# Will this change to a Trainium2 kernel pass its check?

The kernel runs 3 model parts in a row (fnetb, mingru, cerebras) on the 8 cores of one Trainium2 chip. It is written with Tile and Bass and kept as a source tree under src/, which a build step joins into one file. The check builds it, runs it in the instruction-level simulator with the race detector on, and compares the outputs with a reference. The source before the change passes.

## The change

~~~diff
--- a/src/cerebras/keys.py
+++ b/src/cerebras/keys.py
@@ -11,11 +11,9 @@
             i, part = divmod(self.n, 3)
             w, at = c.stream.use(f"key{i}"), 4 + self.n % 4
             bank = ring.take(c, at)
-            for q in (0, 1):
-                for s in (0, 1):
-                    to = bank[:, 256 * q : 256 * q + 256].rearrange("p (f s n) -> p s f n", f=2, s=2)[:, s]
-                    lhsT = w[:, 2 * part + q, 128 * s : 128 * s + 128]
-                    ins = c.PE.matmul(to, lhsT=lhsT, rhs=c.mem["ident"][:].rearrange("p (f n) -> p f n", f=2), start=True, stop=True)
+            for s in range(4):
+                to = bank[:].rearrange("p (f s n) -> p s f n", f=4, s=4)[:, s]
+                ins = c.PE.matmul(to, lhsT=w[:, part, 128 * s : 128 * s + 128], rhs=c.mem["ident"][:].rearrange("p (f n) -> p f n", f=4), start=True, stop=True)
             v = c.pe.by(ins)
             c.holds(c.pe, bank, c.mem["ident"], c.stream.by_name[f"key{i}"].tensor)
             if part == 2:
--- a/src/cerebras/mix.py
+++ b/src/cerebras/mix.py
@@ -10,10 +10,10 @@
     c, mem, out = core, core.mem, core.bank[1]
     wait(c.PE, c.dve, ready)
     waits(c.PE, [t.now for t in c.cached])
-    for q in range(96):
-        for s in (0, 1):
-            lhsT, rhs = mem["values"][:, q, 128 * s : 128 * s + 128], mem["weights_t"][:, s, 2 * q : 2 * q + 2]
-            ins = c.PE.matmul(out[:, 2 * q : 2 * q + 2], lhsT=lhsT, rhs=rhs, start=False, stop=q == 95 and s == 1, skip_group_check=True)
+    for q in range(48):
+        for s in range(4):
+            lhsT, rhs = mem["values"][:, q, 128 * s : 128 * s + 128], mem["weights_t"][:, s, 4 * q : 4 * q + 4]
+            ins = c.PE.matmul(out[:, 4 * q : 4 * q + 4], lhsT=lhsT, rhs=rhs, start=False, stop=q == 47 and s == 3, skip_group_check=True)
     wait(c.DVE, c.pe, c.pe.by(ins))
     v = c.dve.by(c.DVE.tensor_copy(mem["mix_t"][:], out[:, 0:192]))
     c.holds(c.pe, *c.names("new_v", "spread", "values", "weights_t"), out)
--- a/src/cerebras/plan.py
+++ b/src/cerebras/plan.py
@@ -1,27 +1,27 @@
 from src.common.arena import BF, F32
 TENSORS = {
     "v_bias": ("const", 5440, (1, 384), BF), "o_bias": ("const", 6208, (1, 192), BF), "ones32": ("const", 6592, (128, 1), F32),
-    "parity": ("const", 6624, (128, 192), BF),
-    "flipped_keys": ("keys", 0, (128, 192, 128), BF), "values": ("values", 0, (128, 96, 256), BF),
+    "quarter": ("const", 6624, (128, 192), BF),
+    "flipped_keys": ("keys", 0, (128, 192, 128), BF), "values": ("values", 0, (128, 48, 512), BF),
     "row_in": ("act", 16896, (64, 768), BF), "rows_in": ("act", 23040, (64, 768), BF), "stat_in": ("act", 39584, (64, 8), F32),
-    "raw_in": ("act", 39616, (64, 12), F32), "all_mix": ("act", 25728, (128, 8, 192), BF),
+    "raw_in": ("act", 39616, (64, 12), F32), "all_mix": ("act", 6144, (128, 8, 192), BF),
     "all_x": ("act", 18432, (128, 8, 102), F32), "x_sent": ("act", 29600, (128, 102), F32), "h_t": ("act", 3072, (128, 12, 64), BF), "q_t": ("act", 4608, (128, 192), BF),
-    "k_t": ("act", 4992, (128, 192), BF), "qk": ("act", 5376, (128, 192), F32), "new_v": ("act", 24576, (64, 384), BF),
-    "spread": ("act", 25344, (64, 3, 64), BF), "scores": ("act", 0, (128, 192), F32), "weights": ("act", 768, (64, 384), F32),
-    "twice": ("act", 23040, (64, 3, 2, 128), BF), "weights_t": ("act", 37728, (128, 2, 192), BF), "mix_t": ("act", 38496, (128, 192), BF),
+    "k_t": ("act", 4992, (128, 192), BF), "qk": ("act", 5376, (128, 192), F32), "new_v": ("act", 36608, (64, 384), BF),
+    "spread": ("act", 37376, (64, 3, 64), BF), "scores": ("act", 0, (128, 192), F32), "weights": ("act", 768, (64, 384), F32),
+    "fourfold": ("act", 23040, (64, 3, 4, 128), BF), "weights_t": ("act", 34656, (128, 4, 192), BF), "mix_t": ("act", 36192, (128, 192), BF),
     "x_own": ("act", 28800, (128, 192), F32), "end_bias": ("act", 30368, (1, 192), BF),
     "x_slice": ("act", 30752, (128, 192), BF), "peak": ("act", 31136, (64, 16), F32), "y_own": ("act", 31200, (128, 192), BF),
     "wide_rows": ("act", 31584, (128, 1536), BF), "h2_t": ("act", 0, (128, 12, 128), BF), "hidden3": ("act", 3072, (128, 6, 128), BF),
     **{f"all_hidden{n}": ("act", 6144 + 4096 * n, (128, 8, 256), BF) for n in range(3)}, "all_y": ("act", 0, (128, 8, 192), BF),
 }
-def two_by_two(source):
-    return source.rearrange("b h s e -> (b h s e)").rearrange("(q p x) -> p q x", p=128, x=256)
+def by_fours(source):
+    return source.rearrange("b h s e -> (b h s e)").rearrange("(q p x) -> p q x", p=128, x=512)
 def keys(ins, first, last):
-    source = two_by_two(ins["cerebras_k_past"])
-    return [(f"key{i}", source[:, 6 * i : 6 * i + 6, :], (128, 6, 256), 2) for i in range(first, last)]
+    source = by_fours(ins["cerebras_k_past"])
+    return [(f"key{i}", source[:, 3 * i : 3 * i + 3, :], (128, 3, 512), 2) for i in range(first, last)]
 def values(ins, tensor, first, last, key):
-    source = two_by_two(ins["cerebras_v_past"])
-    return [(f"value{i}", source[:, 6 * i : 6 * i + 6, :], tensor, tensor[:, 6 * i : 6 * i + 6, :], key) for i in range(first, last)]
+    source = by_fours(ins["cerebras_v_past"])
+    return [(f"value{i}", source[:, 3 * i : 3 * i + 3, :], tensor, tensor[:, 3 * i : 3 * i + 3, :], key) for i in range(first, last)]
 def heads(ins):
     fours = lambda name: ins[name].rearrange("(k c p) d -> k p c d", p=128, c=4)
     return [(f"c{n}{k}", fours(f"cerebras_w_{n}")[k], (128, 4, 384), 2) for n in "qkv" for k in range(3)]
--- a/src/cerebras/prepare.py
+++ b/src/cerebras/prepare.py
@@ -2,10 +2,11 @@
 def build(core):
     c, V, mem = core, core.DVE, core.mem
     V.memset(mem["ones32"][:], 1.0)
-    v = c.dve.by(V.memset(mem["parity"][:], 0.0))
+    v = c.dve.by(V.memset(mem["quarter"][:], 0.0))
     wait(V, c.dve, v)
-    on = mem["parity"][:].rearrange("p (q f) -> p q f", f=2)
-    V.memset(on[0:64, :, 0], 1.0)
-    c.dve.by(V.memset(on[64:128, :, 1], 1.0))
-    c.holds(c.dve, *c.names("ones32", "parity"))
+    on = mem["quarter"][:].rearrange("p (q f) -> p q f", f=4)
+    for f in range(4):
+        ins = V.memset(on[32 * f : 32 * f + 32, :, f], 1.0)
+    c.dve.by(ins)
+    c.holds(c.dve, *c.names("ones32", "quarter"))
 
--- a/src/cerebras/weights.py
+++ b/src/cerebras/weights.py
@@ -15,10 +15,10 @@
     r, w = softmax.exponentials(c, c.bank[3][0:64, 0:384], c.bank[2][0:64, 0:3], mem["weights"], peak, ready, SCALE)
     wait(c.DVE, c.dve, r)
     wait(c.ACT, c.dve, r)
-    out, source = mem["twice"], mem["weights"][:].rearrange("p (i s n) -> p i s n", i=3, s=2)
+    out, source = mem["fourfold"], mem["weights"][:].rearrange("p (i s n) -> p i s n", i=3, s=4)
     for i in range(3):
-        to = out[:, i].rearrange("p s (f n) -> p s f n", f=2)
-        inp = source[:, i].unsqueeze(2).broadcast_to([64, 2, 2, 64])
+        to = out[:, i].rearrange("p s (f n) -> p s f n", f=4)
+        inp = source[:, i].unsqueeze(2).broadcast_to([64, 4, 4, 32])
         if i == 2:
             a = c.act.by(c.ACT.activation(to, inp, COPY, scale=peak[:, 6 + i : 7 + i]))
         else:
@@ -34,14 +34,16 @@
     c, mem = core, core.mem
     wait(c.PE, c.dve, d)
     wait(c.PE, c.act, a)
-    for s in (0, 1):
-        for i in range(3):
-            to = c.bank[0][:, 192 * s : 192 * s + 192].rearrange("p (b h) -> p h b", h=3)[:, i]
-            ins = c.PE.matmul(to, lhsT=mem["twice"][:, i, s, :], rhs=mem["ident"][0:64, 0:64], start=True, stop=True)
-    wait(c.DVE, c.pe, c.pe.by(ins))
-    mask = mem["parity"][:].unsqueeze(1).broadcast_to([128, 2, 192])
-    v = c.dve.by(c.DVE.tensor_tensor(mem["weights_t"][:], c.bank[0][:, 0:384].rearrange("p (s f) -> p s f", s=2), mask, op=A.mult))
-    c.holds(c.pe, *c.names("twice", "ident"), c.bank[0])
-    c.holds(c.dve, *c.names("weights_t", "parity"), c.bank[0])
+    mask = mem["quarter"][:].unsqueeze(1).broadcast_to([128, 2, 192])
+    for half, bank in enumerate((c.bank[0], c.bank[3])):
+        for s in (0, 1):
+            for i in range(3):
+                to = bank[:, 192 * s : 192 * s + 192].rearrange("p (b h) -> p h b", h=3)[:, i]
+                ins = c.PE.matmul(to, lhsT=mem["fourfold"][:, i, 2 * half + s, :], rhs=mem["ident"][0:64, 0:64], start=True, stop=True)
+        wait(c.DVE, c.pe, c.pe.by(ins))
+        out = mem["weights_t"][:, 2 * half : 2 * half + 2, :]
+        v = c.dve.by(c.DVE.tensor_tensor(out, bank[:, 0:384].rearrange("p (s f) -> p s f", s=2), mask, op=A.mult))
+    c.holds(c.pe, *c.names("fourfold", "ident"), c.bank[0], c.bank[3])
+    c.holds(c.dve, *c.names("weights_t", "quarter"), c.bank[0], c.bank[3])
     return v
 
~~~

## Review

The diff moves all_mix, new_v, spread and weights_t in src/cerebras/plan.py and adds a second use of bank[3], beside that of the softmax, to src/cerebras/weights.py. Where in src/ are these names, mix_t, values and bank[3] used, so that the readers and writers of the moved bytes can be opened?

~~~text
$ grep -rnE 'all_mix|new_v|"spread"|weights_t|mix_t|twice|parity|bank\[3\]|"weights"|"values"|two_by_two' src
src/common/arena.py:3:REGION = {"const": (0, 7168), "keys": (7168, 49152), "values": (56320, 49152), "ring": (105472, 67584), "act": (173056, 39744)}
src/fnetb/plan.py:4:    "cos_t": ("values", 0, (128, 2, 1024), BF), "sin_t": ("values", 4096, (128, 2, 1024), BF), "x_cols": ("values", 8192, (128, 8, 384), BF),
src/fnetb/plan.py:5:    "angles": ("values", 14336, (128, 8, 512), BF), "x_rows": ("values", LATER, (128, 768), BF), "mixed": ("values", LATER + 3072, (128, 3, 512), BF),
src/fnetb/plan.py:6:    "gain_rows": ("values", LATER + 6144, (128, 768), BF), "bias_rows": ("values", LATER + 7680, (128, 768), BF),
src/fnetb/plan.py:7:    "wide": ("values", LATER + 9216, (128, 768), F32), "gain_row": ("act", 23040, (1, 768), BF), "bias_row": ("act", 24576, (1, 768), BF),
src/plan.py:14:    ins, values = core.ins, core.mem["values"]
src/mingru/plan.py:4:    "state": ("values", LATER, (128, 6, 256), F32), "product": ("values", LATER + 6144, (128, 6, 256), F32),
src/mingru/plan.py:5:    "decay": ("values", LATER + 12288, (128, 4, 128), F32), "drop": ("values", LATER + 14336, (128, 4, 128), F32),
src/mingru/plan.py:6:    "feed": ("values", LATER + 16384, (128, 4, 128), F32), "side": ("values", LATER + 18432, (128, 6, 256), BF),
src/mingru/plan.py:7:    "last": ("values", LATER + 22528, (128, 2, 12), F32),
src/mingru/plan.py:8:    "step": ("values", LATER + 22624, (128, 12), F32), "carries": ("values", LATER + 23072, (128, 4, 12), F32),
src/mingru/plan.py:9:    "carry": ("values", LATER + 23264, (128, 2, 6), F32), "step_t": ("act", 35680, (12, 128), F32), "steps_t": ("act", 31584, (12, 8, 128), F32), "opened": ("act", 3072, (128, 2, 256), BF),
src/cerebras/mix.py:8:        c.PE.matmul(to, lhsT=mem["new_v"][:, 128 * i : 128 * i + 128], rhs=mem["spread"][:, i, :], start=i == 0, stop=False, skip_group_check=True)
src/cerebras/mix.py:15:            lhsT, rhs = mem["values"][:, q, 128 * s : 128 * s + 128], mem["weights_t"][:, s, 2 * q : 2 * q + 2]
src/cerebras/mix.py:18:    v = c.dve.by(c.DVE.tensor_copy(mem["mix_t"][:], out[:, 0:192]))
src/cerebras/mix.py:19:    c.holds(c.pe, *c.names("new_v", "spread", "values", "weights_t"), out)
src/cerebras/mix.py:20:    c.holds(c.dve, mem["mix_t"], out)
src/cerebras/mix.py:26:    c.links.gather(c.links.mix, mem["all_mix"][:], mem["mix_t"][:])
src/cerebras/mix.py:27:    c.holds(c.pool, mem["mix_t"], mem["all_mix"])
src/cerebras/plan.py:4:    "parity": ("const", 6624, (128, 192), BF),
src/cerebras/plan.py:5:    "flipped_keys": ("keys", 0, (128, 192, 128), BF), "values": ("values", 0, (128, 96, 256), BF),
src/cerebras/plan.py:7:    "raw_in": ("act", 39616, (64, 12), F32), "all_mix": ("act", 25728, (128, 8, 192), BF),
src/cerebras/plan.py:9:    "k_t": ("act", 4992, (128, 192), BF), "qk": ("act", 5376, (128, 192), F32), "new_v": ("act", 24576, (64, 384), BF),
src/cerebras/plan.py:10:    "spread": ("act", 25344, (64, 3, 64), BF), "scores": ("act", 0, (128, 192), F32), "weights": ("act", 768, (64, 384), F32),
src/cerebras/plan.py:11:    "twice": ("act", 23040, (64, 3, 2, 128), BF), "weights_t": ("act", 37728, (128, 2, 192), BF), "mix_t": ("act", 38496, (128, 192), BF),
src/cerebras/plan.py:17:def two_by_two(source):
src/cerebras/plan.py:20:    source = two_by_two(ins["cerebras_k_past"])
src/cerebras/plan.py:23:    source = two_by_two(ins["cerebras_v_past"])
src/cerebras/weights.py:12:        ins = c.PE.transpose(c.bank[3][0:64, 128 * i : 128 * i + 128], lhsT, mem["ident32"][:])
src/cerebras/weights.py:15:    r, w = softmax.exponentials(c, c.bank[3][0:64, 0:384], c.bank[2][0:64, 0:3], mem["weights"], peak, ready, SCALE)
src/cerebras/weights.py:18:    out, source = mem["twice"], mem["weights"][:].rearrange("p (i s n) -> p i s n", i=3, s=2)
src/cerebras/weights.py:28:        s = c.dve.by(c.DVE.tensor_scalar(mem["spread"][:, i, :], mem["ident"][0:64, 0:64], peak[:, 12 + i : 13 + i], None, op0=A.mult))
src/cerebras/weights.py:29:    c.holds(c.pe, *c.names("scores", "ident32"), c.bank[3])
src/cerebras/weights.py:30:    c.holds(c.act, mem["weights"], peak, out, c.bank[3])
src/cerebras/weights.py:31:    c.holds(c.dve, mem["weights"], peak, out, *c.names("spread", "ident"), c.bank[2], c.bank[3])
src/cerebras/weights.py:40:            ins = c.PE.matmul(to, lhsT=mem["twice"][:, i, s, :], rhs=mem["ident"][0:64, 0:64], start=True, stop=True)
src/cerebras/weights.py:42:    mask = mem["parity"][:].unsqueeze(1).broadcast_to([128, 2, 192])
src/cerebras/weights.py:43:    v = c.dve.by(c.DVE.tensor_tensor(mem["weights_t"][:], c.bank[0][:, 0:384].rearrange("p (s f) -> p s f", s=2), mask, op=A.mult))
src/cerebras/weights.py:44:    c.holds(c.pe, *c.names("twice", "ident"), c.bank[0])
src/cerebras/weights.py:45:    c.holds(c.dve, *c.names("weights_t", "parity"), c.bank[0])
(50 lines in all)
~~~

The grep printed 40 of its 50 lines, among them mix.py:26 gathering mix_t into all_mix and weights.py:12-15 already using bank[3]. From the weights.py hunk: who reads bank[3] and fourfold before the new matmuls, and which waits precede them on PE and DVE?

~~~text
$ cat -n src/cerebras/weights.py | sed -n '1,48p'
1	from concourse import mybir
2	from src.common import softmax
3	from src.common.tick import wait
4	from src.cerebras.config import SCALE
5	A = mybir.AluOpType
6	COPY = mybir.ActivationFunctionType.Copy
7	def rows(core, scored, new):
8	    c, mem, peak = core, core.mem, core.mem["peak"]
9	    wait(c.PE, c.dve, scored)
10	    for i in range(3):
11	        lhsT = mem["scores"][:].rearrange("p (b h) -> p h b", h=3)[:, i]
12	        ins = c.PE.transpose(c.bank[3][0:64, 128 * i : 128 * i + 128], lhsT, mem["ident32"][:])
13	    v = c.pe.by(ins)
14	    ready = [(c.pe, v), (c.pe, new)]
15	    r, w = softmax.exponentials(c, c.bank[3][0:64, 0:384], c.bank[2][0:64, 0:3], mem["weights"], peak, ready, SCALE)
16	    wait(c.DVE, c.dve, r)
17	    wait(c.ACT, c.dve, r)
18	    out, source = mem["twice"], mem["weights"][:].rearrange("p (i s n) -> p i s n", i=3, s=2)
19	    for i in range(3):
20	        to = out[:, i].rearrange("p s (f n) -> p s f n", f=2)
21	        inp = source[:, i].unsqueeze(2).broadcast_to([64, 2, 2, 64])
22	        if i == 2:
23	            a = c.act.by(c.ACT.activation(to, inp, COPY, scale=peak[:, 6 + i : 7 + i]))
24	        else:
25	            d = c.dve.by(c.DVE.tensor_scalar(to, inp, peak[:, 6 + i : 7 + i], None, op0=A.mult))
26	    wait(c.DVE, c.dve, w)
27	    for i in range(3):
28	        s = c.dve.by(c.DVE.tensor_scalar(mem["spread"][:, i, :], mem["ident"][0:64, 0:64], peak[:, 12 + i : 13 + i], None, op0=A.mult))
29	    c.holds(c.pe, *c.names("scores", "ident32"), c.bank[3])
30	    c.holds(c.act, mem["weights"], peak, out, c.bank[3])
31	    c.holds(c.dve, mem["weights"], peak, out, *c.names("spread", "ident"), c.bank[2], c.bank[3])
32	    return d, a, s
33	def columns(core, d, a):
34	    c, mem = core, core.mem
35	    wait(c.PE, c.dve, d)
36	    wait(c.PE, c.act, a)
37	    for s in (0, 1):
38	        for i in range(3):
39	            to = c.bank[0][:, 192 * s : 192 * s + 192].rearrange("p (b h) -> p h b", h=3)[:, i]
40	            ins = c.PE.matmul(to, lhsT=mem["twice"][:, i, s, :], rhs=mem["ident"][0:64, 0:64], start=True, stop=True)
41	    wait(c.DVE, c.pe, c.pe.by(ins))
42	    mask = mem["parity"][:].unsqueeze(1).broadcast_to([128, 2, 192])
43	    v = c.dve.by(c.DVE.tensor_tensor(mem["weights_t"][:], c.bank[0][:, 0:384].rearrange("p (s f) -> p s f", s=2), mask, op=A.mult))
44	    c.holds(c.pe, *c.names("twice", "ident"), c.bank[0])
45	    c.holds(c.dve, *c.names("weights_t", "parity"), c.bank[0])
46	    return v
~~~

From the grep hit mix.py:26, where mix_t is gathered into all_mix, the tile that the diff moves from act 25728 to act 6144: what waits precede this gather, and who reads all_mix afterwards?

~~~text
$ cat -n src/cerebras/mix.py | sed -n '1,60p'
1	from src.common.tick import wait, waits
2	def new(core, spread, valued):
3	    c, mem = core, core.mem
4	    wait(c.PE, c.dve, spread)
5	    wait(c.PE, c.act, valued)
6	    for i in range(3):
7	        to = c.bank[1][:, 0:192].rearrange("p (b h) -> p h b", h=3)[:, i]
8	        c.PE.matmul(to, lhsT=mem["new_v"][:, 128 * i : 128 * i + 128], rhs=mem["spread"][:, i, :], start=i == 0, stop=False, skip_group_check=True)
9	def cached(core, ready):
10	    c, mem, out = core, core.mem, core.bank[1]
11	    wait(c.PE, c.dve, ready)
12	    waits(c.PE, [t.now for t in c.cached])
13	    for q in range(96):
14	        for s in (0, 1):
15	            lhsT, rhs = mem["values"][:, q, 128 * s : 128 * s + 128], mem["weights_t"][:, s, 2 * q : 2 * q + 2]
16	            ins = c.PE.matmul(out[:, 2 * q : 2 * q + 2], lhsT=lhsT, rhs=rhs, start=False, stop=q == 95 and s == 1, skip_group_check=True)
17	    wait(c.DVE, c.pe, c.pe.by(ins))
18	    v = c.dve.by(c.DVE.tensor_copy(mem["mix_t"][:], out[:, 0:192]))
19	    c.holds(c.pe, *c.names("new_v", "spread", "values", "weights_t"), out)
20	    c.holds(c.dve, mem["mix_t"], out)
21	    return v
22	def exchange(core, mixed):
23	    c, mem = core, core.mem
24	    waits(c.POOL, [c.links.sent.now, c.links.lent.now])
25	    wait(c.POOL, c.dve, mixed)
26	    c.links.gather(c.links.mix, mem["all_mix"][:], mem["mix_t"][:])
27	    c.holds(c.pool, mem["mix_t"], mem["all_mix"])
~~~

The mix.py lines showed the wait on links.sent, links.lent and mixed before the gather; the all_mix reader is not there. Where in src/ are lent and sent set, and who reads all_mix?

~~~text
$ grep -rnE 'all_mix|lent|\bsent\b|links\.mix|\.exchange\(|\"all_\{|lend|mix\.new|mix\.cached|def shared|shared\.' src
src/schedule.py:98:    carry.exchange(c, joined)
src/schedule.py:152:    mix.new(c, spread, v)
src/schedule.py:153:    mixed = mix.cached(c, weights.columns(c, d, a))
src/schedule.py:155:    mix.exchange(c, mixed)
src/schedule.py:157:    output.exchange(c, output.project(c))
src/common/sums.py:24:        wait(eng, *c.links.sent.now)
src/common/sums.py:28:    c.links.to_pair(c.links.pair[e], c.links.sent, into[:], out[:])
src/common/sums.py:42:    c.links.to_pair(c.links.shared[e], c.links.lent, xt[:, 1], xt[:, 0])
src/common/flip.py:24:        wait(eng, *c.links.lent.now)
src/common/exchange.py:14:        self.sent, self.lent, self.cast, self.read = (tick(n) for n in ("sent", "lent", "cast", "read"))
src/common/exchange.py:41:            sent = send(arm, rank)
src/common/exchange.py:42:            after[rank] = self.reads[rank] + sent
src/common/exchange.py:43:            if sent:
src/plan.py:10:    for table in (consts.PLAN, columns.PLAN, shared.PLAN, fnetb.TENSORS, mingru.TENSORS, cerebras.TENSORS):
src/cerebras/mix.py:24:    waits(c.POOL, [c.links.sent.now, c.links.lent.now])
src/cerebras/mix.py:26:    c.links.gather(c.links.mix, mem["all_mix"][:], mem["mix_t"][:])
src/cerebras/mix.py:27:    c.holds(c.pool, mem["mix_t"], mem["all_mix"])
src/cerebras/plan.py:7:    "raw_in": ("act", 39616, (64, 12), F32), "all_mix": ("act", 25728, (128, 8, 192), BF),
src/cerebras/out.py:9:    wait(c.PE, *c.links.mix.now)
src/cerebras/out.py:12:        lhsT = mem["all_mix"][:, 2 * g : 2 * g + 2, :].rearrange("p r (b h) -> p h (r b)", h=3)[:, i]
src/cerebras/out.py:16:    c.holds(c.pe, *c.names("ident", "x_slice", "ones", "o_bias", "all_mix"), c.bank[0])
~~~

The first grep was cut and named plan files with act tiles. Asked from the new offsets 6144 for all_mix and 34656 to 37760 for weights_t, mix_t, new_v and spread: which tiles lie in act?

~~~text
$ grep -rnE '\("act", ' src
src/common/shared.py:3:    "xt0": ("act", 0, (128, 2, 6, 128), BF), "xt1": ("act", 3072, (128, 2, 6, 128), BF), "hidden": ("act", 6144, (128, 12, 256), BF),
src/common/shared.py:4:    "send": ("act", 12288, (128, 768), BF), "rows": ("act", 13824, (128, 768), BF), "keep": ("act", 15360, (128, 768), BF),
src/common/shared.py:5:    **{f"recv{e}": ("act", 16896 + 1536 * e, (128, 768), BF) for e in range(4)},
src/common/shared.py:6:    "stat": ("act", 39424, (128, 8), F32), "raw": ("act", 39456, (128, 12), F32), "spare": ("act", 39520, (128, 8), F32),
src/common/shared.py:7:    "square_sums": ("act", 39552, (128, 2), F32),
src/fnetb/plan.py:7:    "wide": ("values", LATER + 9216, (128, 768), F32), "gain_row": ("act", 23040, (1, 768), BF), "bias_row": ("act", 24576, (1, 768), BF),
src/mingru/plan.py:9:    "carry": ("values", LATER + 23264, (128, 2, 6), F32), "step_t": ("act", 35680, (12, 128), F32), "steps_t": ("act", 31584, (12, 8, 128), F32), "opened": ("act", 3072, (128, 2, 256), BF),
src/cerebras/plan.py:6:    "row_in": ("act", 16896, (64, 768), BF), "rows_in": ("act", 23040, (64, 768), BF), "stat_in": ("act", 39584, (64, 8), F32),
src/cerebras/plan.py:7:    "raw_in": ("act", 39616, (64, 12), F32), "all_mix": ("act", 25728, (128, 8, 192), BF),
src/cerebras/plan.py:8:    "all_x": ("act", 18432, (128, 8, 102), F32), "x_sent": ("act", 29600, (128, 102), F32), "h_t": ("act", 3072, (128, 12, 64), BF), "q_t": ("act", 4608, (128, 192), BF),
src/cerebras/plan.py:9:    "k_t": ("act", 4992, (128, 192), BF), "qk": ("act", 5376, (128, 192), F32), "new_v": ("act", 24576, (64, 384), BF),
src/cerebras/plan.py:10:    "spread": ("act", 25344, (64, 3, 64), BF), "scores": ("act", 0, (128, 192), F32), "weights": ("act", 768, (64, 384), F32),
src/cerebras/plan.py:11:    "twice": ("act", 23040, (64, 3, 2, 128), BF), "weights_t": ("act", 37728, (128, 2, 192), BF), "mix_t": ("act", 38496, (128, 192), BF),
src/cerebras/plan.py:12:    "x_own": ("act", 28800, (128, 192), F32), "end_bias": ("act", 30368, (1, 192), BF),
src/cerebras/plan.py:13:    "x_slice": ("act", 30752, (128, 192), BF), "peak": ("act", 31136, (64, 16), F32), "y_own": ("act", 31200, (128, 192), BF),
src/cerebras/plan.py:14:    "wide_rows": ("act", 31584, (128, 1536), BF), "h2_t": ("act", 0, (128, 12, 128), BF), "hidden3": ("act", 3072, (128, 6, 128), BF),
src/cerebras/plan.py:15:    **{f"all_hidden{n}": ("act", 6144 + 4096 * n, (128, 8, 256), BF) for n in range(3)}, "all_y": ("act", 0, (128, 8, 192), BF),
~~~

The grep for lent and sent answered where they are created, exchange.py:14, and that cerebras/out.py:12 reads all_mix. The act listing showed the tile hidden at act 6144 in common/shared.py:3. Which cores' progress do sent, lent and the gather's semaphores prove in exchange.py?

~~~text
$ cat -n src/common/exchange.py | sed -n '1,75p'
1	from concourse.libnrt import PhysicalAddress
2	from concourse.replica_groups import get_dma_mask_from_physical, logical_to_physical_core_id
3	from src.common.tick import Tick, wait
4	ARMS = 128
5	def route(arm, rank):
6	    there = PhysicalAddress.from_phys(logical_to_physical_core_id(arm.logical - arm.logical % 8 + rank))
7	    return dict(pid=there.pnc, routing_id=there.rid, dma_engine_mask=get_dma_mask_from_physical(arm.pa.phys, there.phys))
8	def engines(to):
9	    return bin(to["dma_engine_mask"]).count("1")
10	class Links:
11	    def __init__(self, core):
12	        tick = lambda name: Tick(core.tc, name, fresh=True)
13	        self.core = core
14	        self.sent, self.lent, self.cast, self.read = (tick(n) for n in ("sent", "lent", "cast", "read"))
15	        self.pair, self.shared = ([tick(f"{n}{e}") for e in range(4)] for n in ("pair", "shared"))
16	        self.ends, self.mix, self.x = (tick(n) for n in ("ends_in", "mix_in", "x_in"))
17	        self.hidden = [tick(f"hidden_in{n}") for n in range(3)]
18	        self.rows, self.slices = tick("rows_in"), tick("slices_in")
19	        self.hello = tick("hello")
20	        self.root = [tick(f"root{i}") for i in range(3)]
21	        self.reads = dict.fromkeys(range(8), 0)
22	    def to_pair(self, arrived, read, theirs, mine):
23	        c = self.core
24	        for arm in c.POOL.switch_core_id(n=ARMS):
25	            c.POOL.remote_dma(theirs, mine, arrived.sem, read.sem, **route(arm, arm.logical % 8 ^ 1))
26	        arrived.arrives(16)
27	        read.arrives(16)
28	        return c.pool.by(c.POOL.nop())
29	    def gather(self, arrived, theirs, mine, settle=True):
30	        c, G = self.core, self.core.POOL
31	        G.remote_dma_broadcast_einops(theirs, mine, arrived.sem, self.cast.sem, repeat="R p f -> S p R f")
32	        self.cast.arrives(G.remote_dma_broadcast_local_sem_inc)
33	        arrived.arrives(16)
34	        if settle:
35	            wait(G, *self.cast.now)
36	        c.pool.by(G.nop())
37	    def arms(self, send, landed):
38	        c, after = self.core, dict(self.reads)
39	        for arm in c.POOL.switch_core_id(n=ARMS):
40	            rank = arm.logical % 8
41	            sent = send(arm, rank)
42	            after[rank] = self.reads[rank] + sent
43	            if sent:
44	                c.POOL.wait_ge(self.read.sem, after[rank])
45	            landed(rank)
46	        self.reads = after
47	        return c.pool.by(c.POOL.nop())
48	    def transfer(self, arm, rank, arrived, theirs, mine):
49	        to = route(arm, rank)
50	        self.core.POOL.remote_dma(theirs, mine, arrived.sem, self.read.sem, **to)
51	        return engines(to)
52	    def fan_out(self, arrived, theirs, mine):
53	        G, transfer = self.core.POOL, self.transfer
54	        send = lambda arm, rank: sum(transfer(arm, r, arrived, theirs, mine(r)) for r in range(8)) if rank == 0 else 0
55	        return self.arms(send, lambda rank: G.wait_ge(arrived.sem, 16 if rank < 4 else 8))
56	    def to_root(self, i, theirs, mine):
57	        G, arrived = self.core.POOL, self.root[i]
58	        send = lambda arm, rank: self.transfer(arm, 0, arrived, theirs(rank), mine)
59	        return self.arms(send, lambda rank: G.wait_ge(arrived.sem, 96) if rank == 0 else None)
60	    def greet(self):
61	        c, t = self.core, self.core.mem["hello"]
62	        v = c.dve.by(c.DVE.memset(t[:, 0:8], 0.0))
63	        wait(c.POOL, c.dve, v)
64	        send = lambda arm, rank: self.transfer(arm, rank ^ 1, self.hello, t[:, 8:16], t[:, 0:8])
65	        self.arms(send, lambda rank: c.POOL.wait_ge(self.hello.sem, 16))
66	        c.holds(c.dve, t)
67	        c.holds(c.pool, t)
~~~

The act listing gave hidden as (128, 12, 256) BF from 6144, so 6144 to 12288, over the new all_mix 6144 to 9216; steps_t and step_t also reach weights_t at 34656. From schedule.py:98-157: in which order do these phases run and what waits lie between?

~~~text
$ cat -n src/schedule.py | sed -n '88,165p'
88	    c.links.to_root(0, lambda r: gather[128 * r : 128 * r + 128, :], mem["keep"][:])
89	    c.holds(c.pool, mem["keep"], gather)
90	    c.holds(c.dve, mem["keep"])
91	    c.holds(c.act, mem["keep"])
92	    preload(c, F.Sigmoid)
93	    gates.forget_and_feed(c, mem["xt1"], 0, ready[0])
94	    begun = sides.begin(c, mem["xt1"])
95	    gates.forget_and_feed(c, mem["xt1"], 1, ready[1])
96	    joined = carry.join(c, scan.ends(c))
97	    sided = sides.end(c, mem["xt1"], begun)
98	    carry.exchange(c, joined)
99	    c.stream.pump()
100	    prepared = trail.prepare(c, sided)
101	    c.keys.flip("aaaaaaaaaaaa")
102	    counts = trail.trail(c, carry.combine(c, carry.receive(c)), prepared)
103	    warm(c, 10)
104	    c.stream.pump()
105	    product = lambda s: out.product(c, s, "go", 6, lambda f: (c.dve, counts[s, f]), "out_bias")
106	    sums.send(c, 2, product(1))
107	    product(0)
108	def gated_part(c):
109	    mem = c.mem
110	    c.keys.flip("aaaaaa")
111	    summed = sums.receive(c, 2)
112	    c.stream.pump()
113	    ready = turn_over(c, 2, summed, mingru.EPS, False, mem["xt0"], mingru.MLP_GAIN, keep=mem["keep"], flips="aaaa", idle=12)
114	    counts = gated.up(c, mem["xt0"], ready)
115	    c.stream.pump()
116	    product = lambda s: out.product(c, s, "md", 8, lambda f: (c.dve, counts[f // 2, s]))
117	    sums.send(c, 3, product(1))
118	    product(0)
119	def hand_over(c):
120	    summed = sums.receive(c, 3)
121	    a, d = sums.copy(c, 0, c.mem["keep"], [n for _, n in summed])
122	    wait(c.POOL, c.act, a)
123	    wait(c.POOL, c.dve, d)
124	    keep = c.mem["keep"]
125	    c.stream.pump()
126	    v = c.links.fan_out(c.links.rows, c.mem["row_in"][:], lambda r: keep[64 * (r % 2) : 64 * (r % 2) + 64, :])
127	    c.marks["rows"] = (c.pool, v)
128	    c.sliced = c.links.fan_out(c.links.slices, c.mem["x_slice"][:], lambda r: keep[:, 192 * (r % 4) : 192 * (r % 4) + 192])
129	    c.holds(c.pool, *c.names("keep", "row_in", "x_slice"))
130	    return v
131	def attention(c, arrived, gather):
132	    mem = c.mem
133	    prepare.build(c)
134	    c.links.to_root(1, lambda r: gather[128 * r : 128 * r + 128, :], mem["keep"][:])
135	    c.holds(c.pool, mem["keep"])
136	    c.stream.pump()
137	    while c.keys.n < BANKS:
138	        c.keys.flip("ad"[c.keys.n % 2])
139	        c.stream.pump()
140	    normalized = intake.normalize(c, arrived)
141	    warm(c, 24)
142	    ready = intake.flip(c, normalized)
143	    warm(c, 12)
144	    q, k = heads.query_and_key(c, ready)
145	    v = heads.value(c)
146	    preload(c, F.Exp)
147	    multiplied = scores.multiply(c, q, k)
148	    scored = scores.cached(c, c.keys, q)
149	    new = scores.new(c, multiplied)
150	    c.stream.pump()
151	    d, a, spread = weights.rows(c, scored, new)
152	    mix.new(c, spread, v)
153	    mixed = mix.cached(c, weights.columns(c, d, a))
154	    preload(c, F.Gelu_apprx_tanh)
155	    mix.exchange(c, mixed)
156	def dense_part(c, gathers):
157	    output.exchange(c, output.project(c))
158	    c.holds(c.pool, gathers[1])
159	    c.stream.pump()
160	    warm(c, 90)
161	    dense.up(c, widen.flip(c, widen.normalize(c)))
162	    last.finish(c, dense.down(c))
~~~

exchange.py answered: to_pair reaches only rank^1, fan_out sends from rank 0, in to_root each rank waits for its own send (exchange.py:44) and rank 0 alone for arrivals (exchange.py:59). Open: a fast core's mix gather into hidden of a slow core; fourfold over rows_in; bank[3] reuse; weights_t over steps_t; all_hidden0 over all_mix. Who writes and reads hidden, rows_in and steps_t?

~~~text
$ grep -rnE '\"hidden\"|rows_in|steps_t|step_t|row_in|wide_rows|bias_row\"|all_hidden|"all_x"|gather\(|def product|def gather' src
src/schedule.py:126:    v = c.links.fan_out(c.links.rows, c.mem["row_in"][:], lambda r: keep[64 * (r % 2) : 64 * (r % 2) + 64, :])
src/schedule.py:129:    c.holds(c.pool, *c.names("keep", "row_in", "x_slice"))
src/common/sums.py:2:def product(core, s, terms):
src/common/shared.py:3:    "xt0": ("act", 0, (128, 2, 6, 128), BF), "xt1": ("act", 3072, (128, 2, 6, 128), BF), "hidden": ("act", 6144, (128, 12, 256), BF),
src/common/exchange.py:18:        self.rows, self.slices = tick("rows_in"), tick("slices_in")
src/common/exchange.py:29:    def gather(self, arrived, theirs, mine, settle=True):
src/fnetb/down.py:2:def product(core, s, xt, ready):
src/fnetb/down.py:11:            ins = mm(out, mem["hidden"][:, f, at], w[f // 2][:, f % 2, columns], start=f == 0, stop=s == 1 and f == 11)
src/fnetb/down.py:18:    c.holds(c.pe, mem["hidden"], c.bank[2 * s], c.bank[2 * s + 1])
src/fnetb/tables.py:32:    c.holds(c.pe, *c.names("ones", "gain_row", "bias_row"), *c.bank[4:8])
src/fnetb/plan.py:7:    "wide": ("values", LATER + 9216, (128, 768), F32), "gain_row": ("act", 23040, (1, 768), BF), "bias_row": ("act", 24576, (1, 768), BF),
src/fnetb/columns.py:3:def product(core, s, ready):
src/fnetb/up.py:8:    c, hidden, done = core, core.mem["hidden"], []
src/plan.py:18:    vectors = (("gain_row", "fnetb_g_b0"), ("bias_row", "fnetb_b_b0"), ("down_bias", "fnetb_b_m0down"), ("out_bias", "mingru_b_o"))
src/mingru/trail.py:20:            ins = V.scalar_tensor_tensor(mem["hidden"][:, f, at], mem["product"][:, f, at], mem["carry"][:, s, f : f + 1], mem["state"][:, f, at], op0=A.mult, op1=A.add)
src/mingru/trail.py:22:    c.holds(c.dve, *c.names("product", "state", "carry", "hidden"))
src/mingru/plan.py:9:    "carry": ("values", LATER + 23264, (128, 2, 6), F32), "step_t": ("act", 35680, (12, 128), F32), "steps_t": ("act", 31584, (12, 8, 128), F32), "opened": ("act", 3072, (128, 2, 256), BF),
src/mingru/up.py:21:            ins = c.DVE.tensor_tensor(mem["hidden"][:, 2 * p : 2 * p + 2, tokens(slot)], two(bank[:, 256:512]), two(mem["opened"][:, r, :]), op=A.mult)
src/mingru/up.py:27:    c.holds(c.dve, mem["opened"], mem["hidden"])
src/mingru/out.py:2:def product(core, s, name, chunks, ready, bias=None):
src/mingru/out.py:7:        terms.append((mem["hidden"][:, f, at], lambda h, f=f: w[f // 2][:, f % 2, 384 * h : 384 * h + 384], ready(f)))
src/mingru/out.py:13:    c.holds(c.pe, mem["hidden"])
src/mingru/carry.py:25:    v = c.dve.by(c.DVE.tensor_copy(mem["step_t"][:], bank[0:12, 0:128]))
src/mingru/carry.py:28:    c.links.gather(c.links.ends, mem["steps_t"][:], mem["step_t"][:])
src/mingru/carry.py:30:    c.holds(c.dve, mem["step_t"])
src/mingru/carry.py:31:    c.holds(c.pool, mem["step_t"])
src/mingru/carry.py:37:        ins = c.PE.transpose(bank[:, 12 * r : 12 * r + 12], mem["steps_t"][:, r, :], mem["ident32"][0:12, 0:12])
src/mingru/carry.py:38:    c.holds(c.pe, mem["steps_t"], mem["ident32"], bank)
src/cerebras/mix.py:26:    c.links.gather(c.links.mix, mem["all_mix"][:], mem["mix_t"][:])
src/cerebras/intake.py:6:    c, x = core, core.mem["row_in"]
src/cerebras/intake.py:22:            ins = c.PE.matmul(c.bank[h][:, 64 * i : 64 * i + 64], lhsT=mem["rows_in"][:, at : at + 128], rhs=mem["ident"][0:64, 0:64], start=True, stop=True)
src/cerebras/intake.py:31:    c.holds(c.pe, *c.names("rows_in", "ident"), c.bank[0], c.bank[1])
src/cerebras/widen.py:7:    c, mem, x, rows = core, core.mem, core.mem["all_x"], core.mem["wide_rows"]
src/cerebras/widen.py:27:            ins = c.PE.matmul(c.bank[j][:, 128 * i : 128 * i + 128], lhsT=mem["wide_rows"][:, at : at + 128], rhs=mem["ident"][:], start=True, stop=True)
src/cerebras/widen.py:37:    c.holds(c.pe, *c.names("wide_rows", "ident"), *c.bank[0:4])
src/cerebras/plan.py:6:    "row_in": ("act", 16896, (64, 768), BF), "rows_in": ("act", 23040, (64, 768), BF), "stat_in": ("act", 39584, (64, 8), F32),
src/cerebras/plan.py:8:    "all_x": ("act", 18432, (128, 8, 102), F32), "x_sent": ("act", 29600, (128, 102), F32), "h_t": ("act", 3072, (128, 12, 64), BF), "q_t": ("act", 4608, (128, 192), BF),
src/cerebras/plan.py:14:    "wide_rows": ("act", 31584, (128, 1536), BF), "h2_t": ("act", 0, (128, 12, 128), BF), "hidden3": ("act", 3072, (128, 6, 128), BF),
src/cerebras/plan.py:15:    **{f"all_hidden{n}": ("act", 6144 + 4096 * n, (128, 8, 256), BF) for n in range(3)}, "all_y": ("act", 0, (128, 8, 192), BF),
src/cerebras/dense.py:23:        mine, theirs = mem["hidden3"][:, 2 * n : 2 * n + 2, :].rearrange("p a t -> p (a t)"), mem[f"all_hidden{n}"]
(45 lines in all)
~~~

The grep answered: hidden is written in mingru/trail.py:20 and mingru/up.py:21 and read at mingru/out.py:7; steps_t is read in mingru/carry.py:37 and rows_in in intake.py:22; these writers stand before mix in schedule.py. From the out.py hit: which engine reads hidden, and does any wait to other cores follow?

~~~text
$ cat -n src/mingru/out.py | sed -n '1,20p'
1	from src.common import sums
2	def product(core, s, name, chunks, ready, bias=None):
3	    c, mem = core, core.mem
4	    w = [c.stream.use(f"{name}{k}") for k in range(chunks // 2)]
5	    at, terms = slice(128 * s, 128 * s + 128), []
6	    for f in range(chunks):
7	        terms.append((mem["hidden"][:, f, at], lambda h, f=f: w[f // 2][:, f % 2, 384 * h : 384 * h + 384], ready(f)))
8	    if s == 0:
9	        terms.append((mem["ident"][:], lambda h: mem["keep"][:, 384 * h : 384 * h + 384], None))
10	        if bias:
11	            terms.append((mem["ones"][:], lambda h: mem[bias][:, 384 * h : 384 * h + 384], c.late.now))
12	    counts = sums.product(c, s, terms)
13	    c.holds(c.pe, mem["hidden"])
14	    if s == 0:
15	        c.stream.free(*(f"{name}{k}" for k in range(chunks // 2)))
16	        c.holds(c.pe, *c.names("ident", "keep"), *(c.names(bias, "ones") if bias else ()))
17	    return counts
~~~

out.py:7 passes hidden to sums.product as a PE operand and holds it for c.pe at line 13; out.py:1-17 contains no wait on another core. From mix.py:26 through exchange.py:31: does remote_dma_broadcast_einops itself wait for the receivers, and does the race detector follow remote writes?

~~~text
$ grep -rnE 'remote_dma_broadcast|[Rr]emote.*(race|barrier|order|handshake|credit)|vector clock|race.*(remote|cores|cross)' docs
(library or docs, not printed)
~~~

The docs grep did not show whether the broadcast waits for receivers or how the detector treats remote writes; it pointed to collectives.md line 380 on remote DMA into a peer. What does that page require before a peer's memory may be written, and does the broadcast supply it?

~~~text
$ cat -n docs/trainium-docs/collectives.md | sed -n '374,400p'
(library or docs, not printed)
~~~

collectives.md:380 asks that a remote DMA into a peer come after a handshake among ranks that include this peer, which shows that the peer has entered; it names no hand-over of a buffer by the broadcast. From exchange.py:31, what do the library's own lines say of remote_dma_broadcast_einops, of a receiver being ready, and of races between remote writes and reads?

~~~text
$ grep -rnE 'def remote_dma_broadcast|remote_dma_broadcast_einops|[Rr]eceiver.*(ready|free|wait|buffer|done)|[Rr]ace.*([Rr]emote|peer|cross-core|other core)|([Rr]emote|peer|cross-core|other core).*[Rr]ace' lib/concourse
(library or docs, not printed)
~~~

The library grep did not show a receiver being awaited; it listed cross-core race detection in bass_interp.py lines 5275 and 5583. Closed: head layout and bounds on the diff. Open: softmax reads of bank[3], rows_in under fourfold, output.project's order. What does the check report for hidden against all_mix?

## Verdict

1. The change packs four heads per slice q of values and moves all_mix from act 25728 to 6144. Its 8 * 192 * 2 = 3072 bytes end at 9216, inside hidden (shared.py:3), 6144 + 12 * 256 * 2 = 12288.
2. mingru/out.py:7 gives hidden to PE products, last for "md" (schedule.py:116). On one core, mix.exchange comes later and waits for mixed (mix.py:25).
3. all_mix is also written by other cores: mix.py:26 broadcasts. sent and lent (mix.py:24) come from to_pair, which reaches rank^1 (exchange.py:25). fan_out sends from rank 0 and waits for no progress of ranks 2 to 7 (exchange.py:52-55). In to_root each rank waits for its own send (exchange.py:44) and rank 0 alone for arrivals (exchange.py:59). The carry gather (schedule.py:98) precedes the gated part. So nothing read orders rank 6's "md" reads before rank 2's broadcast. The old bytes 25728 to 28800 lay outside hidden.
4. Layout: key 4n+s, quarter f and columns 4q+f agree between keys, weights and mix on the diff.
5. bank[3]: PE waits for d and a (weights.py:35-36), issued after the softmax; its inside was not read, so likely closed. weights_t over steps_t: carry.py:37 reads it earlier on this core. rows_in under fourfold and all_hidden0 over all_mix stay open, weighed as minor.
6. The heaviest risk is step 3: likely an unordered remote write against PE reads, a data race.

Forecast: data race.

## The check

~~~text
tile_stack_fnetb_mingru_cerebras.py: 50 modules, 1609 lines
E   concourse.bass_interp.WorkerRaceCondition: Worker process crashed during simulation: 2 (exit code 1), 3 (exit code 1), 4 (exit code 1), 5 (exit code 1), 6 (exit code 1), 7 (exit code 1), 8 (exit code 1)
E   Worker 2 raised bass_rust.RaceCondition: Multi-core race on timed_kernel/all_mix_151: prior op issued by core 1, current op issued by core 2 (detected on core 1)
E   WRITE(timed_kernel/all_mix_151) without proper synchronization with prior op READ(timed_kernel/hidden_102) which is core 1 PE instruction #1054, but this WRITE is only synchronized with core 1 PE instructions through #1042.
E   Prior Instruction I-4879 :  PE Matmult out=[dt.float32@bank1_set:[[512, 128], [1, 384]]] in=[dt.bfloat16@timed_kernel/md1_3548_set+384:[[1536, 128], [1, 384]], dt.bfloat16@timed_kernel/hidden_102_set+512:[[3072, 128], [1, 128]]] start_tensor_calc=False stop_tensor_calc=False tile_size=(128, 128) tile_position=(0, 0)  layer=timed_kernel
E   Current Instruction I-6918 :  PL RemoteDMABroadcastHostgenTriggerAnt wait:S[dve]>=169 out=[dt.bfloat16@timed_kernel/all_mix_151_set:[[1536, 128], [1, 1536]]] in=[dt.bfloat16@timed_kernel/mix_t_164_set:[[192, 128], [1, 192]]] contiguous_bytes=384 remote_sem=158 remote_sem_name=mix_in local_sem_update=SyncUpdate(sync_type='semaphore', id=147, ant_name='cast', update_mode='sem-add-imm', update_value=16, update_reg=None) src_stride_d=0 src_stride_i=262144 src_stride_j=0 dst_stride_s=384 dst_stride_i=262144 dst_stride_j=0 dim_i=128 dim_j=1 dst_shared=False cce=0 cce_dtype=0 replica_group_size=8 port_peer_only=False  layer=timed_kernel
E   Prior READ AP: PhysicalAccessPattern(ap=[[3072, 128], [1, 128]], offset=512, dtype=dt.bfloat16, dynamic_ap_info=None, memref='timed_kernel/hidden_102', memsetref='timed_kernel/hidden_102_set', shape_register=None, bass_ap=None)
E   Current WRITE AP: PhysicalAccessPattern(ap=[[1536, 128], [1, 192]], offset=384, dtype=dt.bfloat16, dynamic_ap_info=None, memref='timed_kernel/all_mix_151', memsetref='timed_kernel/all_mix_151_set', shape_register=None, bass_ap=None)
E   Shadow view of prior READ:301
E   Shadow view of current WRITE:2070
E   Prior Instruction Traceback:
E     File "test_sim_stack_fnetb_mingru_cerebras.py", line 1161, in test_tile_stack_fnetb_mingru_cerebras
E       _rtest()
E     File "test_sim_stack_fnetb_mingru_cerebras.py", line 867, in test_tile_stack_fnetb_mingru_cerebras
E       _ret = tile_stack_fnetb_mingru_cerebras_kernel(tc, ins, outs)
E     File "src/main.py:17, in tile_stack_fnetb_mingru_cerebras_kernel
E       schedule__run(tc, ins, outs)
E     File "src/schedule.py:23, in schedule__run
E       schedule__gated_part(c)
E     File "src/schedule.py:118, in schedule__gated_part
E       product(0)
E     File "src/schedule.py:116, in <lambda>
E       product = lambda s: mingru_out__product(c, s, "md", 8, lambda f: (c.dve, counts[f // 2, s]))
E     File "src/mingru/out.py:12, in mingru_out__product
E       counts = common_sums__product(c, s, terms)
E     File "src/common/sums.py:8, in common_sums__product
E       ins = c.PE.matmul(c.bank[2 * s + h][:, 0:384], lhsT=lhsT, rhs=rhs(h), start=i == 0, stop=i == len(terms) - 1)
E   Current Instruction Traceback:
E     File "test_sim_stack_fnetb_mingru_cerebras.py", line 1161, in test_tile_stack_fnetb_mingru_cerebras
E       _rtest()
E     File "test_sim_stack_fnetb_mingru_cerebras.py", line 867, in test_tile_stack_fnetb_mingru_cerebras
E       _ret = tile_stack_fnetb_mingru_cerebras_kernel(tc, ins, outs)
E     File "src/main.py:17, in tile_stack_fnetb_mingru_cerebras_kernel
E       schedule__run(tc, ins, outs)
E     File "src/schedule.py:24, in schedule__run
E       schedule__attention(c, schedule__hand_over(c), gathers[1])
E     File "src/schedule.py:155, in schedule__attention
E       cerebras_mix__exchange(c, mixed)
E     File "src/cerebras/mix.py:26, in cerebras_mix__exchange
E       c.links.gather(c.links.mix, mem["all_mix"][:], mem["mix_t"][:])
E     File "src/common/exchange.py:31, in gather
E       G.remote_dma_broadcast_einops(theirs, mine, arrived.sem, self.cast.sem, repeat="R p f -> S p R f")
E     File "concourse/bass.py", line 830, in remote_dma_broadcast_einops
E   (The other workers' errors are in this exception's `raised`, and on stderr.)
1 failed
~~~

## Finding the cause

The output answered: a PE read of hidden at schedule.py:118 on core 1 races with core 2's all_mix write. The printed act listing shows hidden at 6144; by the diff, bytes 25728 to 26112 lie inside fourfold. From the arena.py hit of the first grep: how are act tiles placed?

~~~text
$ cat -n src/common/arena.py | sed -n '1,60p'
1	from concourse import mybir
2	BF, F32 = mybir.dt.bfloat16, mybir.dt.float32
3	REGION = {"const": (0, 7168), "keys": (7168, 49152), "values": (56320, 49152), "ring": (105472, 67584), "act": (173056, 39744)}
4	END = 212800
5	class Arena:
6	    def __init__(self, nc):
7	        self.nc, self.base = nc, -(-nc.sbuf_base // 32) * 32
8	        nc.alloc_sbuf_tensor("arena", [128, END], mybir.dt.uint8)
9	        self.banks = [nc.alloc_psum_tensor(f"bank{i}", [128, 512], F32) for i in range(8)]
10	        self.at = {}
11	    def place(self, name, region, offset, shape, dtype=BF):
12	        start, size = REGION[region]
13	        n = 2 if dtype == BF else 4
14	        for d in shape[1:]:
15	            n *= d
16	        assert offset + n <= size, (name, offset + n, size)
17	        assert offset % 32 == 0, name
18	        t = self.nc.alloc_sbuf_tensor_at(name, list(shape), dtype, offset=self.base + start + offset)
19	        self.at[name] = t
20	        return t
21	    def plan(self, table):
22	        for name, row in table.items():
23	            self.place(name, *row)
24	    def __getitem__(self, name):
25	        return self.at[name]
~~~

arena.py:18 places each tile at a fixed offset and takes no account of neighbours. Candidate: fourfold at 6144, all_mix back at 25728. From the grep hit out.py:9-16, does a slow core finish its PE work before it sends x, which precedes all_hidden0 over fourfold?

~~~text
$ cat -n src/cerebras/out.py | sed -n '1,40p'
1	from src.common.arena import BF
2	from src.common.tick import wait
3	def project(core):
4	    c, mem, out = core, core.mem, core.bank[0][:, 0:192]
5	    w = c.stream.use("co")
6	    wait(c.PE, c.pool, c.sliced)
7	    c.PE.matmul(out, lhsT=mem["ident"][:], rhs=mem["x_slice"][:], start=True, stop=False)
8	    c.PE.matmul(out, lhsT=mem["ones"][:], rhs=mem["o_bias"][:], start=False, stop=False)
9	    wait(c.PE, *c.links.mix.now)
10	    for head in range(12):
11	        g, i = divmod(head, 3)
12	        lhsT = mem["all_mix"][:, 2 * g : 2 * g + 2, :].rearrange("p r (b h) -> p h (r b)", h=3)[:, i]
13	        ins = c.PE.matmul(out, lhsT=lhsT, rhs=w[:, head, :], start=False, stop=head == 11)
14	    v = c.pe.by(ins)
15	    c.stream.free("co")
16	    c.holds(c.pe, *c.names("ident", "x_slice", "ones", "o_bias", "all_mix"), c.bank[0])
17	    return v
18	def exchange(core, summed):
19	    c, mem, x = core, core.mem, core.mem["x_sent"]
20	    out = c.bank[0][:, 0:192]
21	    wait(c.DVE, c.pe, summed)
22	    c.DVE.tensor_copy(x[:, 0:96].bitcast(BF), out)
23	    v = c.dve.by(c.DVE.bn_stats(x[:, 96:102], out))
24	    c.dve.by(c.DVE.tensor_copy(mem["x_own"][:], out))
25	    wait(c.POOL, c.dve, v)
26	    c.links.gather(c.links.x, mem["all_x"][:], x[:])
27	    c.holds(c.dve, x, mem["x_own"], c.bank[0])
28	    c.holds(c.pool, x, mem["all_x"])
~~~

out.py:9-26 showed that x is sent only after the PE product of project, which follows the fourfold matmuls on PE. Still open are the softmax waits that order fourfold writes after the PE reads of hidden and reads of bank[3]. What does softmax.exponentials wait for, by its lines?

~~~text
$ grep -rnE . src/common/softmax.py
1:from concourse import mybir
2:from src.common.tick import wait
3:A, EXP = mybir.AluOpType, mybir.ActivationFunctionType.Exp
4:def exponentials(core, scores, more, weights, small, ready, scale):
5:    c, V = core, core.DVE
6:    for tick, n in ready:
7:        wait(V, tick, n)
8:    v = c.dve.by(V.tensor_reduce(small[:, 0:3], scores.rearrange("p (i s) -> p i s", i=3), axis=mybir.AxisListType.X, op=A.max))
9:    wait(V, c.dve, v)
10:    v = c.dve.by(V.tensor_tensor(small[:, 0:3], small[:, 0:3], more, op=A.max))
11:    wait(V, c.dve, v)
12:    v = c.dve.by(V.tensor_scalar(small[:, 3:6], small[:, 0:3], -scale, None, op0=A.mult))
13:    wait(V, c.dve, v)
14:    w = c.dve.by(V.scalar_tensor_tensor(small[:, 9:12], more, scale, small[:, 3:6], op0=A.mult, op1=A.add))
15:    wait(c.ACT, c.dve, v)
16:    for i in range(3):
17:        at = slice(128 * i, 128 * i + 128)
18:        c.ACT.activation(weights[:, at], scores[:, at], EXP, bias=small[:, 3 + i : 4 + i], scale=scale, accum_out=small[:, 6 + i : 7 + i])
19:    wait(c.ACT, c.dve, w)
20:    a = c.act.by(c.ACT.activation(small[:, 9:12], small[:, 9:12], EXP))
21:    wait(V, c.act, a)
22:    v = c.dve.by(V.tensor_tensor(small[:, 6:9], small[:, 6:9], small[:, 9:12], op=A.add))
23:    wait(V, c.dve, v)
24:    v = c.dve.by(V.reciprocal(small[:, 6:9], small[:, 6:9]))
25:    wait(V, c.dve, v)
26:    w = c.dve.by(V.tensor_tensor(small[:, 12:15], small[:, 9:12], small[:, 6:9], op=A.mult))
27:    return v, w
~~~

softmax.py:6-21 showed DVE waiting for the PE ticks and ACT for DVE, so the fourfold writes follow the PE reads of hidden on their own core; bank[3] is read by DVE (line 8) and ACT (line 18), and PE waits for d and a before its new use. The output mentioned other workers' errors on stderr. Do check.log's messages name any pair of tiles besides hidden and all_mix?

~~~text
$ grep -rnE 'without proper synchronization|Multi-core race|potentially conflicting|uninitialized|[0-9]+ (failed|passed)' check.log
16:Worker 2 failed:
31:bass_rust.RaceCondition: Multi-core race on timed_kernel/all_mix_151: prior op issued by core 1, current op issued by core 2 (detected on core 1)
82:Worker 3 failed:
97:bass_rust.RaceCondition: Multi-core race on timed_kernel/all_mix_151: prior op issued by core 2, current op issued by core 5 (detected on core 2)
148:Worker 5 failed:
163:bass_rust.RaceCondition: Multi-core race on timed_kernel/all_mix_151: prior op issued by core 4, current op issued by core 2 (detected on core 4)
214:Worker 6 failed:
229:bass_rust.RaceCondition: Multi-core race on timed_kernel/all_mix_151: prior op issued by core 5, current op issued by core 2 (detected on core 5)
280:Worker 7 failed:
295:bass_rust.RaceCondition: Multi-core race on timed_kernel/all_mix_151: prior op issued by core 6, current op issued by core 2 (detected on core 6)
346:Worker 4 failed:
361:bass_rust.RaceCondition: Multi-core race on timed_kernel/all_mix_151: prior op issued by core 3, current op issued by core 2 (detected on core 3)
412:Worker 8 failed:
427:bass_rust.RaceCondition: Multi-core race on timed_kernel/all_mix_151: prior op issued by core 7, current op issued by core 2 (detected on core 7)
492:E   Worker 2 raised bass_rust.RaceCondition: Multi-core race on timed_kernel/all_mix_151: prior op issued by core 1, current op issued by core 2 (detected on core 1)
493:E   WRITE(timed_kernel/all_mix_151) without proper synchronization with prior op READ(timed_kernel/hidden_102) which is core 1 PE instruction #1054, but this WRITE is only synchronized with core 1 PE instructions through #1042.
~~~

check.log answered: each race it lists is on all_mix; the one pair printed in full is all_mix written against hidden read. The patch gives 6144 to the local fourfold and restores all_mix to 25728. Do all cores then run without a race, and do the outputs agree with the reference?

The race detector names a WRITE of all_mix by core 2 against a READ of hidden by PE on core 1 (instruction 1054), for which the write is ordered only through 1042. The read is the "md" product of schedule.py:118; the write is the broadcast of mix.py:26. The changed line of src/cerebras/plan.py puts all_mix at act 6144 to 9216, inside hidden, 6144 to 12288. The waits of mix.py:24-25 are on the writing core's own ticks, so a fast core can send while a peer still reads hidden. The printed lines of check.log also show races on all_mix detected on cores 2 to 7; they do not show the tile read. fourfold, written and read by one core, can take 6144: DVE and ACT write it after the PE transposes of weights.py:12. all_mix then returns to 25728, which fourfold no longer covers.

~~~diff
--- a/src/cerebras/plan.py
+++ b/src/cerebras/plan.py
@@ -4,11 +4,11 @@
     "quarter": ("const", 6624, (128, 192), BF),
     "flipped_keys": ("keys", 0, (128, 192, 128), BF), "values": ("values", 0, (128, 48, 512), BF),
     "row_in": ("act", 16896, (64, 768), BF), "rows_in": ("act", 23040, (64, 768), BF), "stat_in": ("act", 39584, (64, 8), F32),
-    "raw_in": ("act", 39616, (64, 12), F32), "all_mix": ("act", 6144, (128, 8, 192), BF),
+    "raw_in": ("act", 39616, (64, 12), F32), "all_mix": ("act", 25728, (128, 8, 192), BF),
     "all_x": ("act", 18432, (128, 8, 102), F32), "x_sent": ("act", 29600, (128, 102), F32), "h_t": ("act", 3072, (128, 12, 64), BF), "q_t": ("act", 4608, (128, 192), BF),
     "k_t": ("act", 4992, (128, 192), BF), "qk": ("act", 5376, (128, 192), F32), "new_v": ("act", 36608, (64, 384), BF),
     "spread": ("act", 37376, (64, 3, 64), BF), "scores": ("act", 0, (128, 192), F32), "weights": ("act", 768, (64, 384), F32),
-    "fourfold": ("act", 23040, (64, 3, 4, 128), BF), "weights_t": ("act", 34656, (128, 4, 192), BF), "mix_t": ("act", 36192, (128, 192), BF),
+    "fourfold": ("act", 6144, (64, 3, 4, 128), BF), "weights_t": ("act", 34656, (128, 4, 192), BF), "mix_t": ("act", 36192, (128, 192), BF),
     "x_own": ("act", 28800, (128, 192), F32), "end_bias": ("act", 30368, (1, 192), BF),
     "x_slice": ("act", 30752, (128, 192), BF), "peak": ("act", 31136, (64, 16), F32), "y_own": ("act", 31200, (128, 192), BF),
     "wide_rows": ("act", 31584, (128, 1536), BF), "h2_t": ("act", 0, (128, 12, 128), BF), "hidden3": ("act", 3072, (128, 6, 128), BF),
~~~

The check likely passes. The mix broadcast should land on bytes 25728 to 28800, outside hidden, and fourfold should follow the PE reads of hidden on its own core. A later write of all_hidden0 over fourfold should be ordered by the x exchange, and the outputs should match the reference.

~~~text
tile_stack_fnetb_mingru_cerebras.py: 50 modules, 1609 lines
Relative error of output 0 in the simulator: 3.646e-03
Relative error of output 1 in the simulator: 6.246e-03
Relative error of output 2 in the simulator: 7.350e-03
1 passed
~~~

The fix was run again with one part left out at a time (lines of the changed kernel):
- src/cerebras/plan.py:7: needed; without it: E   concourse.bass_interp.WorkerRaceCondition: Worker process crashed during simulation: 1 (exit code 1), 2 (exit code 1), 4 (exit code 1), 5 (exit code 1), 6 (exit code 1), 7 (exit code 1), 8 (exit c
- src/cerebras/plan.py:11: needed; without it: E   concourse.bass_interp.WorkerRaceCondition: Worker process crashed during simulation: 2 (exit code 1), 3 (exit code 1), 4 (exit code 1), 5 (exit code 1), 6 (exit code 1), 7 (exit code 1), 8 (exit c

## Why

The change moved all_mix in src/cerebras/plan.py to act 6144, inside hidden (6144 to 12288). The broadcast at mix.py:26 writes all_mix on other cores too, while the waits at mix.py:24-25 use the sending core's own ticks. The detector raised RaceCondition: core 2's write of all_mix was not ordered after core 1's PE read of hidden in the "md" product (schedule.py:118).

With all_mix at 25728 and fourfold at 6144, the check passed. Leaving out either edit brought back WorkerRaceCondition, tile pairs not printed: without plan.py:7, all_mix and fourfold share 6144; without plan.py:11, fourfold (23040 to 26112) overlaps all_mix. So those two runs do not isolate hidden.

To carry away: the mix broadcast raced when all_mix lay inside hidden, and held at 25728, outside hidden and outside twice or fourfold.

Read before the verdict: src/cerebras/weights.py:1-48, src/cerebras/mix.py:1-60, src/common/exchange.py:1-75, src/schedule.py:88-165, src/mingru/out.py:1-20, docs/trainium-docs/collectives.md:374-400.
